# Will this change to a Trainium2 kernel pass its check?

The kernel runs 3 model parts in a row (ast, owsm, falcon3) on the 8 cores of one Trainium2 chip. It is written with Tile and Bass and kept as a source tree under src/, which a build step joins into one file. The check builds it, runs it in the instruction-level simulator with the race detector on, and compares the outputs with a reference. The source before the change passes.

## The change

~~~diff
--- a/src/traffic.py
+++ b/src/traffic.py
@@ -15,6 +15,10 @@
     sp.wait_ge(s.arr[9], 16)
     stream.issue_rows(k, sp, owsm_plan.rows(k, pid))
     nxt = stream.issue(k, owsm[5:19], nxt)
+    for e in (10, 11, 12):
+        for v in range(2, 17, 2):
+            sp.wait_ge(s.arr[e], v)
+            sp.nop(nofuse=True)
     sp.wait_ge(s.arr[13], 16)
     return stream.issue(k, owsm[19:27], nxt)
 def branches(k, nxt):
~~~

## Review

The diff adds, in src/traffic.py, waits on s.arr[10], s.arr[11] and s.arr[12] for 2 to 16 in steps of 2, each with a nop, ahead of the wait on s.arr[13]. Which function holds the hunk, and what does the sp queue issue before and after it?

~~~text
$ cat -n src/traffic.py | sed -n '1,60p'
1	from src.ast import plan as ast_plan
2	from src.common import stream
3	from src.falcon3 import plan as f3_plan
4	from src.owsm import plan as owsm_plan
5	def ast(k, pid):
6	    sp, s = k.sp, k.s
7	    first, second, owsm = ast_plan.loads(k, 0), ast_plan.loads(k, 1), owsm_plan.loads(k)
8	    nxt = stream.issue(k, ast_plan.x_load(k) + first[0:3], 0)
9	    sp.wait_ge(s.arr[1], 16)
10	    nxt = stream.issue(k, first[3:12], nxt)
11	    sp.wait_ge(s.pick, 1)
12	    nxt = stream.issue(k, second[0:9], nxt)
13	    sp.wait_ge(s.arr[5], 16)
14	    nxt = stream.issue(k, second[9:12] + owsm[0:5], nxt)
15	    sp.wait_ge(s.arr[9], 16)
16	    stream.issue_rows(k, sp, owsm_plan.rows(k, pid))
17	    nxt = stream.issue(k, owsm[5:19], nxt)
18	    sp.wait_ge(s.arr[13], 16)
19	    return stream.issue(k, owsm[19:27], nxt)
20	def branches(k, nxt):
21	    sp, s = k.sp, k.s
22	    loads = owsm_plan.loads(k)
23	    sp.wait_ge(s.arr[18], 16)
24	    nxt = stream.issue(k, loads[27:35], nxt)
25	    sp.wait_ge(s.arr[20], 16)
26	    sp.wait_ge(s.prj, 18)
27	    nxt = stream.issue(k, loads[35:43] + f3_plan.gate_up(k, 0, 9), nxt)
28	    sp.wait_ge(s.arr[16], 16)
29	    return nxt
30	def rest(k, nxt):
31	    sp, s = k.sp, k.s
32	    sp.wait_ge(s.arr[24], 16)
33	    return stream.issue(k, f3_plan.gate_up(k, 9, 16), nxt)
34	def gates(k, nxt):
35	    k.sp.wait_ge(k.s.arr[29], 16)
36	    stream.issue(k, f3_plan.down(k), nxt)
37	    k.sp.wait_ge(k.s.arr[27], 16)
~~~

The hunk lies in ast() of src/traffic.py: sp waits arr[9] at line 15, issues owsm rows and owsm[5:19] at lines 16 and 17, then waits arr[13] at line 18. Which lines in src increment, wait on or clear s.arr?

~~~text
$ grep -rnE '\barr\b' src
src/traffic.py:9:    sp.wait_ge(s.arr[1], 16)
src/traffic.py:13:    sp.wait_ge(s.arr[5], 16)
src/traffic.py:15:    sp.wait_ge(s.arr[9], 16)
src/traffic.py:18:    sp.wait_ge(s.arr[13], 16)
src/traffic.py:23:    sp.wait_ge(s.arr[18], 16)
src/traffic.py:25:    sp.wait_ge(s.arr[20], 16)
src/traffic.py:28:    sp.wait_ge(s.arr[16], 16)
src/traffic.py:32:    sp.wait_ge(s.arr[24], 16)
src/traffic.py:35:    k.sp.wait_ge(k.s.arr[29], 16)
src/traffic.py:37:    k.sp.wait_ge(k.s.arr[27], 16)
src/schedule.py:144:            k.sp.wait_ge(s.arr[e], 16)
src/common/mlp.py:7:    k.pe.wait_ge(s.arr[e], 16)
src/common/mlp.py:47:    k.pe.wait_ge(s.arr[e], 16)
src/common/project.py:5:    k.pe.wait_ge(s.arr[e], 16)
src/common/exchange.py:2:    k.pool.remote_dma_broadcast_einops(dst, src, k.s.arr[e], done or k.s.sent[e % 8], repeat=pattern)
src/common/exchange.py:4:    k.pool.remote_dma_broadcast_einops(dst, src, k.s.arr[e], k.s.sent[e % 8], rearrange=pattern)
src/common/sems.py:73:    s.arr = [tc.alloc_semaphore(f"arrive{i}", fresh=True) for i in range(arrivals)]
src/owsm/att.py:10:    k.pe.wait_ge(s.arr[cfg.MIX], 16)
src/owsm/layer.py:108:    k.pool.wait_ge(s.arr[cfg.BRANCH + 1], 16)
src/owsm/layer.py:132:    k.pool.wait_ge(k.s.arr[f3_cfg.INPUT], 16)
src/owsm/branch.py:9:    k.pe.wait_ge(s.arr[cfg.NORM + c], 16)
src/owsm/branch.py:31:        k.pe.wait_ge(s.arr[cfg.BRANCH + j], 16)
src/ast/layer.py:75:    k.pe.wait_ge(s.arr[e + 2], 16)
src/ast/layer.py:79:    k.pe.wait_ge(s.arr[e + 3], 16)
src/falcon3/down.py:31:    k.pe.wait_ge(s.arr[cfg.SUMS + half], 16)
src/falcon3/enter.py:22:    k.pe.wait_ge(s.arr[cfg.PART], 16)
src/falcon3/enter.py:32:    k.dve.wait_ge(s.arr[cfg.INPUT], 16)
src/falcon3/enter.py:36:    k.act.wait_ge(s.arr[cfg.INPUT], 16)
~~~

The list shows increments of arr through remote_dma_broadcast_einops at src/common/exchange.py lines 2 and 4, waits at value 16 elsewhere, and allocation with fresh=True at src/common/sems.py line 73. What do the two exchange functions send and on which semaphores?

~~~text
$ cat -n src/common/exchange.py | sed -n '1,20p'
1	def gather(k, e, dst, src, pattern, done=None):
2	    k.pool.remote_dma_broadcast_einops(dst, src, k.s.arr[e], done or k.s.sent[e % 8], repeat=pattern)
3	def scatter(k, e, dst, src, pattern):
4	    k.pool.remote_dma_broadcast_einops(dst, src, k.s.arr[e], k.s.sent[e % 8], rearrange=pattern)
~~~

The arr list shows every listed wait at 16 and increments at src/common/exchange.py lines 2 and 4. How do the libraries and pages describe a semaphore race, and is a wait that different increments can meet reported at each intermediate value?

~~~text
$ grep -rnE '(?i)semaphore.{0,20}rac|sem_race|racy.{0,20}sem|ambiguous|different increments|SemaphoreRace' docs
(library or docs, not printed)
~~~

src/common/exchange.py lines 2 and 4 send broadcasts with arr[e] as the arrival semaphore and sent[e % 8] as the default completion; the docs search found only an unrelated line of collectives.md. Where do the libraries define remote_dma_broadcast_einops and any race rule for semaphores?

~~~text
$ grep -rnE 'remote_dma_broadcast|(?i)(semaphore|sem)[ _-]?rac(e|y)|race.{0,40}semaphore' lib/concourse
(library or docs, not printed)
~~~

The search named bass.py line 811 and bass_interp.py line 2868, which puts the race detector's replay ahead of the semaphore increment for each message pending from another worker, but no stated rule. src/ast/layer.py lines 75 and 79 wait on arr[e + 2] and arr[e + 3]. Which exchanges in that file raise arr[10], arr[11] and arr[12], and after which work?

~~~text
$ cat -n src/ast/layer.py | sed -n '28,100p'
28	def center(k, layer, c, half):
29	    at = 4 * layer + 2 * half + c + 1
30	    norm.center(k, c, cfg.TILES, (4, 5)[c] if half == 0 else (6, 1)[c], 14 * layer + 7 * half, at, at)
31	def scale(k, layer, c, half):
32	    t = k.t
33	    e = cfg.EXCHANGES * layer + 4 * half + c
34	    norm.scale(k, c, cfg.TILES, (4, 5)[c] if half == 0 else (6, 1)[c], 14 * layer + 7 * half, t.eps[:, 0:1],
35	               (t.an0, t.an1)[c], (t.ag0, t.ag1)[c], e, e - 4 if e >= 4 else None)
36	def carry(k, layer, half):
37	    at = (cfg.B_O, cfg.B_DOWN)[half] + 6 * layer
38	    for c in range(2):
39	        norm.carry(k, c, cfg.TILES, 14 * layer + 7 * half, k.t.vec0[:, at:at + 6])
40	def project_chunk(k, layer, c):
41	    t, s = k.t, k.s
42	    at = cfg.bias_col(layer, 0)
43	    if c == 0:
44	        k.pe.wait_ge(s.fin, 4 * layer + 2)
45	        warm.warm(k, 6, (9, 13)[layer])
46	    elif layer == 0:
47	        k.pe.wait_ge(s.fin, 1)
48	    project.project(k, c, getattr(t, f"a{layer}_qkv"), (t.ag0, t.ag1)[c], cfg.TILES, ((6, 7, 0), (1, 2, 3))[c], t.bias[:, at:at + 3],
49	                    cfg.EXCHANGES * layer + c, 6 * layer, 4 * layer)
50	def attend(k, layer):
51	    t, s = k.t, k.s
52	    e = cfg.EXCHANGES * layer
53	    at = cfg.bias_col(layer, 2)
54	    project.turn_v(k, 4, 4 * layer, layer)
55	    mixes = (t.mixs0, t.mixs1)
56	    def send(c):
57	        mix = mixes[c][:].rearrange("p (s t) -> p s t", s=8)
58	        exchange.scatter(k, e + 2 + c, (t.mixg0, t.mixg1)[c][:], mix, "R p S t -> S p R t")
59	    for i in (2, 3, 6, 7):
60	        k.act.wait_ge(s.sent[i], 16 * layer)
61	    attention.attention(k, t.bias[:, at:at + 1], 10 * layer, 2 * layer + 2, 4 * layer + 4, layer + 1,
62	                        lambda i: mixes[i // 3][:, i % 3 * 128:i % 3 * 128 + 128], {3: lambda: send(0), 5: lambda: send(1)})
63	def mix_out(k, layer, c, tiles):
64	    t, s = k.t, k.s
65	    got, width = (t.mixg0, t.mixg1)[c], (48, 32)[c]
66	    mm = local.product(k, getattr(t, f"a{layer}_o"), got, 8, tiles, width, (7, 0)[c])
67	    if cfg.TILES - 1 in tiles:
68	        mm.then_inc(s.acc, 1)
69	def between(k, layer, before, beside):
70	    s = k.s
71	    e = cfg.EXCHANGES * layer
72	    wait_loads(k, k.pe, layer, cfg.O, 4)
73	    k.pe.wait_ge(s.mix, 5 * layer + 5)
74	    before()
75	    k.pe.wait_ge(s.arr[e + 2], 16)
76	    mix_out(k, layer, 0, range(0, 6))
77	    residual.add(k, 0, cfg.TILES, 7, 4 * layer + 1, 4 * layer + 1)
78	    center(k, layer, 0, 1)
79	    k.pe.wait_ge(s.arr[e + 3], 16)
80	    mix_out(k, layer, 1, range(0, 3))
81	    scale(k, layer, 0, 1)
82	    mix_out(k, layer, 1, range(3, 6))
83	    residual.add(k, 1, cfg.TILES, 0, 4 * layer + 2, 4 * layer + 2)
84	    center(k, layer, 1, 1)
85	    k.pe.wait_ge(s.res, 4 * layer + 3)
86	    beside()
87	    scale(k, layer, 1, 1)
88	    carry(k, layer, 1)
89	    k.act.preload_act_table(AF.Gelu_apprx_tanh)
90	def feed_chunk(k, layer, c):
91	    t, s = k.t, k.s
92	    at = cfg.bias_col(layer, 3)
93	    if c == 0:
94	        k.pe.wait_ge(s.fin, 4 * layer + 4)
95	        warm.warm(k, 2, 8)
96	    mlp.up(k, c, getattr(t, f"a{layer}_up"), (t.ag0, t.ag1)[c], cfg.TILES, cfg.HIDDEN, AF.Gelu_apprx_tanh, t.bias[:, at:at + 3],
97	           cfg.EXCHANGES * layer + 4 + c, 6 * layer + 3 * c)
98	    if c == 0:
99	        wait_loads(k, k.pe, layer, cfg.DOWN, 3)
100	        k.pe.wait_ge(s.norm[1], 14 * layer + 14)
~~~

src/ast/layer.py line 58 scatters on e + 2 + c, lines 33 to 35 pass e to norm.scale, and lines 75 to 87 place those waits in order; lines 33 and 52 take e from cfg.EXCHANGES, whose value was not shown. What do the libraries' detector sources say about semaphores whose increments come from several writers?

~~~text
$ grep -rnE '(?i)(race.?detector|RaceDetector|detect_race|unordered|concurrent).{0,90}(sem|inc|wait)|(sem|inc|wait).{0,60}(race.?detect|RaceDetector|unordered|concurrent)' lib/concourse
(library or docs, not printed)
~~~

The search pointed to lib/concourse/bass_interp_rust.pyi line 222, the semaphores handed to a RaceDetector, and gave no rule for several writers. Which lines of that stub state when a semaphore wait counts as racy or ordered?

~~~text
$ grep -rnE '(?i)rac(e|y|ing)|semaphore|vector clock|happens|ordered|threshold' lib/concourse/bass_interp_rust.pyi
(library or docs, not printed)
~~~

The search pointed to lib/concourse/bass_interp_rust.pyi lines 411 and 419, register_wait_thresholds and update_semaphore; the matched lines do not state the race rule. What does the stub around them say of thresholds, updates from several increments and waits below the final value?

~~~text
$ cat -n lib/concourse/bass_interp_rust.pyi | sed -n '375,450p'
(library or docs, not printed)
~~~

lib/concourse/bass_interp_rust.pyi lines 375 to 450 show signatures but not the race rule, so that is still open. src/ast/layer.py takes e from cfg.EXCHANGES. Which exchanges across src carry events 10, 11 and 12, and what do the event constants hold?

~~~text
$ grep -rnE 'exchange\.(gather|scatter)\(|EXCHANGES\b.*=|^[ ]*(NORM|MIX|BRANCH|PART|INPUT|SUMS|ARRIVALS)\b.*=|PART, .*=|arrivals|(sem_clear|clear_sem|range_clear)' src
src/schedule.py:15:ARRIVALS = 34
src/common/norm.py:41:    exchange.gather(k, e, g[:].rearrange("p r f t -> p r (f t)"), n[:].rearrange("p f t -> p (f t)"), "R p c -> S p R c")
src/common/mlp.py:43:    exchange.scatter(k, e, (t.pdst0, t.pdst1)[c][:, :, 0:width], (t.psrc0, t.psrc1)[c][:, :, 0:width], "R p S c -> S p R c")
src/common/outlet.py:16:    exchange.gather(k, e, dram[:, :], k.t.yrow[0:OWN, 0:tiles * 128], "R p f -> S (R p) f", k.s.out)
src/common/sems.py:67:def alloc(tc, ring, arrivals):
src/common/sems.py:73:    s.arr = [tc.alloc_semaphore(f"arrive{i}", fresh=True) for i in range(arrivals)]
src/owsm/att.py:7:    exchange.scatter(k, cfg.MIX, k.t.mixg[:], windows(k.t.mixs[:], 80, WIDE), "R p S t -> S p R t")
src/owsm/config.py:10:NORM, BRANCH, MIX, NORM_M, SUMS = 17, 19, 21, 23, 25
src/owsm/branch.py:24:        exchange.scatter(k, cfg.BRANCH + j, t.bdst[:, :, j, :], windows(t.bsrc[:, j, :], 80, WIDE), "R p S c -> S p R c")
src/ast/config.py:4:EXCHANGES = 8
src/ast/layer.py:58:        exchange.scatter(k, e + 2 + c, (t.mixg0, t.mixg1)[c][:], mix, "R p S t -> S p R t")
src/falcon3/down.py:28:    exchange.scatter(k, cfg.SUMS + half, t.f_dst[:, half, :, :], t.f_src[:, 8 * half:8 * half + 8, :], "R p S t -> S p R t")
src/falcon3/down.py:43:    exchange.gather(k, cfg.OUT + half, t.f_all[0:N, :, half, :], t.f_row[0:N, half, :], "R p c -> S p R c")
src/falcon3/config.py:6:PART, INPUT, SUMS, OUT = 28, 29, 30, 32
src/falcon3/enter.py:19:    exchange.scatter(k, cfg.PART, k.t.f_got[:], k.t.f_part[:], "R p S t -> S p R t")
src/falcon3/enter.py:29:    exchange.gather(k, cfg.INPUT, t.f_y[:], t.f_tile[:], "R p t -> S p R t")
~~~

src/ast/config.py line 4 sets EXCHANGES to 8, so layer 1 has e = 8: src/ast/layer.py line 58 scatters on 10 and 11, and src/common/norm.py line 41 gathers on 12 and 13. The race rule is open. Do the pages state how the race detector treats waits and partial counts?

~~~text
$ grep -rnE '(?i)race.?detect|race condition|(racy|race).{0,80}(wait|sem)|(wait|sem).{0,80}(racy|race\b)|partial count|remote_sem|which (sender|increment)' docs
(library or docs, not printed)
~~~

The matched lines of the pages tell of racing transfers but do not state how the race detector treats partial counts, so that stays open; src/common/exchange.py lines 2 and 4 give each event one arrival semaphore for the broadcast. Do the library sources state whether a wait that any of several increments can satisfy is reported, and by which message?

~~~text
$ grep -rnE 'class .*Race|Race[A-Za-z]*(Error|Kind|Report)|[Ss]emaphore [Rr]ace|[Ss]em[a-z_]*_race|increments?.{0,40}(any order|in either order|not ordered|unordered)|(any|which|different|other) (one )?(of )?(the |several )?increments?|(different|several|two) (cores|senders|engines|writers).{0,30}increment|[Pp]artial (sem|count|wait|arriv)|arriv.{0,30}any order' lib/concourse
(library or docs, not printed)
~~~

The last search did not show a rule: its pattern matched unrelated lines such as those of lib/concourse/dve_ops_raw.py, so the detector's treatment of partial counts stays open. arr[10] to arr[12] are each raised by exchanges, and the new waits below 16 ask for partial counts. What does the check report for a wait that arrivals from several cores can satisfy?

## Verdict

1. The change adds sp waits on arr[10], arr[11] and arr[12] at 2, 4, up to 16, each followed by a nop, between src/traffic.py lines 17 and 18. The loads it issues keep their order.
2. Memory: no tile, offset or transfer changes. The wait on arr[13] at line 18 still precedes owsm[19:27], so the edit removes no guard.
3. Deadlock: src/ast/config.py line 4 gives EXCHANGES 8, so layer 1 has e = 8. src/ast/layer.py line 58 scatters on 10 and 11; line 33 gives 12 and 13 for half 1, passed to norm.scale, and src/common/norm.py line 41 gathers. Lines 75 to 87 trace the work of 10, 11, 12 before that of 13, which the old queue already awaited at the same place. A new cycle is unlikely; the body of norm.scale above line 41 was not read.
4. Semaphore race: src/common/exchange.py lines 2 and 4 raise arr[e] by broadcast. The printed arr waits elsewhere ask for 16. The likely reading is 2 from each of 8 senders, so 2 to 14 can be met by different senders' arrivals, and no line read orders those senders.
5. The detector's rule was not found, so whether it reports a partial count is open. This risk weighs most, and a semaphore race is the likely result.

Forecast: semaphore race.

## The check

~~~text
tile_stack_ast_owsm_falcon3.py: 36 modules, 1510 lines
E   concourse.bass_interp.WorkerRaceCondition: Worker process crashed during simulation: 1 (exit code 1), 2 (exit code 1), 3 (exit code 1), 4 (exit code 1), 5 (exit code 1), 6 (exit code 1), 7 (exit code 1), 8 (exit code 1)
E   Worker 1 raised bass_rust.SemaphoreRace: core 7 (I-1707) increments semaphore 201:arrive10 from 2 to 4 and is ordered neither after SP (I-305)'s wait for it >= 2 nor after core 0 (I-1707) (incremented it to 2), which that wait counted: on hardware it may land first and be what that wait saw instead.
E   (The other workers' errors are in this exception's `raised`, and on stderr.)
1 failed
~~~

## Finding the cause

The output answers the question: SemaphoreRace, core 7 raising arrive10 from 2 to 4 is not ordered after SP (I-305)'s wait for 2 or after core 0's increment. Do the other workers' errors in check.log name the same semaphore, wait and kind?

~~~text
$ grep -rnE 'SemaphoreRace|RaceCondition:|Deadlock' check.log
31:bass_rust.SemaphoreRace: core 7 (I-1707) increments semaphore 201:arrive10 from 2 to 4 and is ordered neither after SP (I-305)'s wait for it >= 2 nor after core 0 (I-1707) (incremented it to 2), which that wait counted: on hardware it may land first and be what that wait saw instead.
47:bass_rust.SemaphoreRace: core 0 (I-1707) increments semaphore 201:arrive10 from 2 to 4 and is ordered neither after SP (I-305)'s wait for it >= 2 nor after core 7 (I-1707) (incremented it to 2), which that wait counted: on hardware it may land first and be what that wait saw instead.
63:bass_rust.SemaphoreRace: core 0 (I-1707) increments semaphore 201:arrive10 from 2 to 4 and is ordered neither after SP (I-305)'s wait for it >= 2 nor after core 3 (I-1707) (incremented it to 2), which that wait counted: on hardware it may land first and be what that wait saw instead.
79:bass_rust.SemaphoreRace: core 0 (I-1707) increments semaphore 201:arrive10 from 2 to 4 and is ordered neither after SP (I-305)'s wait for it >= 2 nor after core 5 (I-1707) (incremented it to 2), which that wait counted: on hardware it may land first and be what that wait saw instead.
95:bass_rust.SemaphoreRace: core 0 (I-1707) increments semaphore 201:arrive10 from 2 to 4 and is ordered neither after SP (I-305)'s wait for it >= 2 nor after core 2 (I-1707) (incremented it to 2), which that wait counted: on hardware it may land first and be what that wait saw instead.
111:bass_rust.SemaphoreRace: core 0 (I-1707) increments semaphore 201:arrive10 from 2 to 4 and is ordered neither after SP (I-305)'s wait for it >= 2 nor after core 1 (I-1707) (incremented it to 2), which that wait counted: on hardware it may land first and be what that wait saw instead.
127:bass_rust.SemaphoreRace: core 0 (I-1707) increments semaphore 201:arrive10 from 2 to 4 and is ordered neither after SP (I-305)'s wait for it >= 2 nor after core 4 (I-1707) (incremented it to 2), which that wait counted: on hardware it may land first and be what that wait saw instead.
143:bass_rust.SemaphoreRace: core 0 (I-1707) increments semaphore 201:arrive10 from 2 to 4 and is ordered neither after SP (I-305)'s wait for it >= 2 nor after core 6 (I-1707) (incremented it to 2), which that wait counted: on hardware it may land first and be what that wait saw instead.
157:E   concourse.bass_interp.WorkerRaceCondition: Worker process crashed during simulation: 1 (exit code 1), 2 (exit code 1), 3 (exit code 1), 4 (exit code 1), 5 (exit code 1), 6 (exit code 1), 7 (exit code 1), 8 (exit code 1)
158:E   Worker 1 raised bass_rust.SemaphoreRace: core 7 (I-1707) increments semaphore 201:arrive10 from 2 to 4 and is ordered neither after SP (I-305)'s wait for it >= 2 nor after core 0 (I-1707) (incremented it to 2), which that wait counted: on hardware it may land first and be what that wait saw instead.
~~~

The other errors agree: all eight reports in check.log name arrive10, SP (I-305)'s wait for 2, and an increment from 2 to 4 by a core unordered with the first one. The patch replaces the stepped counts by one wait at 16 on each event. Does the kernel pass with sp still waiting for arr[10] to arr[12] there?

SemaphoreRace names arrive10, that is arr[10], and SP (I-305)'s wait for >= 2. Each core's broadcast, src/ast/layer.py line 58 through src/common/exchange.py line 4, raises the receiver's arr[10] by 2, as the messages show with one increment to 2 and the next from 2 to 4. The increments of different senders are not ordered with each other. On worker 1 the increment of core 0 met the wait, then that of core 7 raised 2 to 4; either could have landed first, so the wait at 2 does not identify a sender. The added loop over v in range(2, 17, 2) in src/traffic.py sets this off. A wait at 16 needs all eight increments, 8 times 2, so their order no longer matters. arr[11] and arr[12] have the same loop and likely the same fault.

~~~diff
--- a/src/traffic.py
+++ b/src/traffic.py
@@ -16,9 +16,8 @@
     stream.issue_rows(k, sp, owsm_plan.rows(k, pid))
     nxt = stream.issue(k, owsm[5:19], nxt)
     for e in (10, 11, 12):
-        for v in range(2, 17, 2):
-            sp.wait_ge(s.arr[e], v)
-            sp.nop(nofuse=True)
+        sp.wait_ge(s.arr[e], 16)
+        sp.nop(nofuse=True)
     sp.wait_ge(s.arr[13], 16)
     return stream.issue(k, owsm[19:27], nxt)
 def branches(k, nxt):
~~~

The kernel likely passes: each new wait asks for the full 16, which every sender's increment must precede, and the wait on arr[13] and the loads stay in their places. The remaining risk is an unexpected order on the sp queue.

~~~text
tile_stack_ast_owsm_falcon3.py: 36 modules, 1509 lines
Relative error of output 0 in the simulator: 4.131e-03
Relative error of output 1 in the simulator: 5.190e-03
Relative error of output 2 in the simulator: 6.160e-03
1 passed
~~~

## Why

In src/traffic.py the change made the sp queue wait on arr[10], arr[11] and arr[12] at 2, 4 and on to 16. For arr[10], src/ast/layer.py line 58 scatters through src/common/exchange.py line 4. All eight reports are SemaphoreRace on SP (I-305)'s wait for 2: one core took arrive10 to 2, and another core's increment from 2 to 4 is ordered neither after that wait nor after the first increment. With a single wait at 16 and one nop for each event, the check passed. The runs do not isolate arr[11], arr[12] or the counts 4 to 14, since the patch removed those partial waits together and the reports name arrive10 at 2.

In these runs, a wait at 2 on an arr semaphore raised by unordered cores failed, while arr waits at 16 held.

Read before the verdict: src/traffic.py:1-60, src/common/exchange.py:1-20, src/ast/layer.py:28-100, lib/concourse/bass_interp_rust.pyi:375-450.
